# Will this change to a Trainium2 kernel pass its check?

The kernel runs 3 model parts in a row (vith, minicpm2, bitnet) on the 8 cores of one Trainium2 chip. It is written with Tile and Bass and kept as a source tree under src/, which a build step joins into one file. The check builds it, runs it in the instruction-level simulator with the race detector on, and compares the outputs with a reference. The source before the change passes.

## The change

~~~diff
--- a/src/common/consts.py
+++ b/src/common/consts.py
@@ -7,6 +7,7 @@
     arena.buf("ones", (P, P), BF16, first, last)
     arena.buf("ones32", (P, P), F32, first, last)
     arena.buf("power", (P, P), F32, first, last)
+    arena.buf("warm", (P, 512), BF16, first, last)
     arena.buf("causal", (P, P), BF16, first, last)
 def make(k):
     nc = k.nc
@@ -15,5 +16,6 @@
     nc.vector.memset(k.buf("ones")[:], 1.0)
     nc.vector.memset(k.buf("ones32")[:], 1.0)
     nc.vector.memset(k.buf("power")[:], -0.5)
+    nc.vector.memset(k.buf("warm")[:], 1.0)
     masks.make_causal_mask(nc, k.buf("causal")[:], NEVER)
 
--- a/src/common/matmul.py
+++ b/src/common/matmul.py
@@ -6,7 +6,7 @@
 def keep_warm(k, n):
     out = k.bank("sc", (128, 512))
     for _ in range(n):
-        k.nc.tensor.matmul(out, lhsT=k.buf("ident")[:], rhs=k.buf("box_A0")[:, :512], start=True, stop=True)
+        k.nc.tensor.matmul(out, lhsT=k.buf("ident")[:], rhs=k.buf("warm")[:], start=True, stop=True)
 def fold(nc, out, ident, parts):
     accumulate(nc, out, [(ident, p) for p in parts])
 
--- a/src/common/softmax.py
+++ b/src/common/softmax.py
@@ -5,6 +5,7 @@
     t: int
     h: int
     blocks: int
+    scores: object = None
     p: object = None
     pT: object = None
 def softmax(k, scores, p, total):
@@ -18,31 +19,44 @@
     it.pT = k.scratch((P, 4, P), BF16, "pT", 3)
     k.copy(it.pT[:, : it.blocks, :], ps)
 def attend(k, cfg, chunks, blocks_of, scores, values, out_of, done):
-    nc, heads, hd = k.nc, cfg.HEADS, cfg.HD
+    heads = cfg.HEADS
     items = [Item(t, h, blocks_of(t)) for t in chunks for h in range(heads)]
-    totals, accs = {}, {}
+    rows = {t: Rows(k, cfg, out_of(t)) for t in chunks}
+    def score(it):
+        it.scores = k.bank("sc", (P, it.blocks * P))
+        scores(it, it.scores)
+    score(items[0])
     for i in range(len(items) + 2):
+        if i + 1 < len(items):
+            score(items[i + 1])
         if i < len(items):
             it = items[i]
-            if it.h == 0:
-                totals[it.t] = k.scratch((P, heads), F32, "sm_total", 3)
-            ps = k.bank("sc", (P, it.blocks * P))
-            scores(it, ps)
             it.p = k.scratch((P, 512), BF16, "p", 3)
-            softmax(k, ps, it.p[:, : it.blocks * P], totals[it.t][:, it.h : it.h + 1])
+            softmax(k, it.scores, it.p[:, : it.blocks * P], rows[it.t].total(it.h))
         if 0 <= i - 1 < len(items):
             turn(k, items[i - 1])
         if i >= 2:
             it = items[i - 2]
-            if it.h == 0:
-                accs[it.t] = k.bank("ac", (P, heads, hd))
-            acc = accs[it.t]
-            for b in range(it.blocks):
-                nc.tensor.matmul(acc[:, it.h, :], lhsT=it.pT[:, b, :], rhs=values(it, b), start=b == 0, stop=b == it.blocks - 1)
+            rows[it.t].mix(it, values)
             if it.h == heads - 1:
-                inv = k.scratch((P, heads), F32, "sm_inv", 2)
-                nc.vector.reciprocal(inv[:], totals[it.t][:])
-                nc.vector.tensor_mul(out_of(it.t), acc, inv[:].unsqueeze(2).broadcast_to([P, heads, hd]))
                 done(it.t)
         yield
+class Rows:
+    def __init__(self, k, cfg, out):
+        self.k, self.heads, self.hd, self.out = k, cfg.HEADS, cfg.HD, out
+        self.totals = self.acc = None
+    def total(self, h):
+        if h == 0:
+            self.totals = self.k.scratch((P, self.heads), F32, "sm_total", 3)
+        return self.totals[:, h : h + 1]
+    def mix(self, it, values):
+        nc = self.k.nc
+        if it.h == 0:
+            self.acc = self.k.bank("ac", (P, self.heads, self.hd))
+        for b in range(it.blocks):
+            nc.tensor.matmul(self.acc[:, it.h, :], lhsT=it.pT[:, b, :], rhs=values(it, b), start=b == 0, stop=b == it.blocks - 1)
+        if it.h == self.heads - 1:
+            inv = self.k.scratch((P, self.heads), F32, "sm_inv", 2)
+            nc.vector.reciprocal(inv[:], self.totals[:])
+            nc.vector.tensor_mul(self.out, self.acc, inv[:].unsqueeze(2).broadcast_to([P, self.heads, self.hd]))
 
--- a/src/schedule.py
+++ b/src/schedule.py
@@ -55,15 +55,19 @@
     b_out_proj.load_gain(k)
     stream.issue(v_plan.LOADS)
     consts.make(k)
-    v_norm_in.normalize(k, 0)
-    v_norm_in.normalize_on_act(k, 1)
     v_norm_in.load_own_rows(k, pid)
+    stats = [v_norm_in.statistics(k, t) for t in A.range]
+    for t, (low, r) in zip(A.range, stats):
+        v_norm_in.apply(k, t, low, r)
+    stats = [v_norm_in.statistics(k, t) for t in B.range[:1]]
+    keep_warm(k, 12)
     v_norm_in.prepare(k)
     v_norm_in.turn(k, A)
-    v_norm_in.normalize(k, 2)
+    stats += [v_norm_in.statistics(k, t) for t in B.range[1:]]
+    for t, (low, r) in zip(B.range, stats):
+        v_norm_in.apply(k, t, low, r)
     vectors.turn(k)
     v_qkv.prepare(k)
-    v_norm_in.normalize(k, 3)
     run(v_qkv.run(k, A))
     v_norm_in.turn(k, B)
     small = chain(*(call(v_norm_in.turn_own_rows, k, g) for g in (A, B)), m_rope.make(k), call(b_rope.make, k))
@@ -107,17 +111,17 @@
     b_attention.send(k)
     m_handover.finish(k, B)
     run(m_handover.turn_rows(k, B))
-    keep_warm(k, 6)
+    keep_warm(k, 14)
     b_out_proj.project(k)
     b_out_proj.send(k)
     m_handover.send_rows(k, B)
     m_handover.store(k, A)
-    keep_warm(k, 8)
+    keep_warm(k, 16)
     b_out_proj.normalize(k)
     b_ffn.up(k)
     b_ffn.send(k)
     m_handover.store(k, B)
-    keep_warm(k, 8)
+    keep_warm(k, 16)
     b_ffn.down(k)
     b_ffn.output(k, k.outs[2])
 
--- a/src/vith/norm_in.py
+++ b/src/vith/norm_in.py
@@ -21,34 +21,22 @@
         for i, t in enumerate(g.range):
             rows = k.ins["vith_x"][bass.ds(pid * OWN + t * P, OWN), :]
             pool.dma_start(out=xs[i * OWN : (i + 1) * OWN, :], in_=rows)
-def root(k, var):
-    v = k.scratch((P, 1), F32, "norm_v", 2)
-    k.nc.vector.tensor_scalar_add(v[:], var, c.EPS)
-    r = k.scratch((P, 1), F32, "norm_r", 2)
-    k.nc.gpsimd.tensor_tensor(r[:], v[:], k.buf("power")[:, :1], ALU.pow)
-    return r
-def normalize(k, t):
-    nc, x, h, n = k.nc, k.buf("v_x")[:, t, :], k.buf("v_h")[:, t, :], c.D // PIECE
+def statistics(k, t):
+    nc, pool, x, n = k.nc, k.nc.gpsimd, k.buf("v_x")[:, t, :], c.D // PIECE
     stats = k.scratch((P, n, 6), F32, "ln_stats", 2)
     for i in range(n):
         nc.vector.bn_stats(stats[:, i, :], x[:, i * PIECE : (i + 1) * PIECE])
     mv = k.scratch((P, 2), F32, "ln_mv", 2)
     nc.vector.bn_aggr(mv[:], stats[:])
-    r = root(k, mv[:, 1:2])
-    nc.vector.tensor_scalar(h, x, mv[:, 0:1], r[:], ALU.subtract, ALU.mult)
-def normalize_on_act(k, t):
-    act, pool, x, h = k.nc.scalar, k.nc.gpsimd, k.buf("v_x")[:, t, :], k.buf("v_h")[:, t, :]
-    sums = k.scratch((P, 2), F32, "ln_sums", 1)
-    act.activation(h, x, ACT.Copy, accum_out=sums[:, 0:1])
-    low = k.scratch((P, 1), F32, "ln_low", 1)
-    pool.tensor_scalar_mul(low[:], sums[:, 0:1], -1.0 / c.D)
-    act.activation(h, x, ACT.Square, bias=low[:], accum_out=sums[:, 1:2])
-    r = k.scratch((P, 1), F32, "ln_r", 1)
-    pool.tensor_scalar(r[:], sums[:, 1:2], 1.0 / c.D, c.EPS, ALU.mult, ALU.add)
+    r = k.scratch((P, 1), F32, "ln_r", 4)
+    pool.tensor_scalar_add(r[:], mv[:, 1:2], c.EPS)
     pool.tensor_tensor(r[:], r[:], k.buf("power")[:, :1], ALU.pow)
-    bias = k.scratch((P, 1), F32, "ln_bias", 1)
-    pool.tensor_tensor(bias[:], low[:], r[:], ALU.mult)
-    act.activation(h, x, ACT.Identity, bias=bias[:], scale=r[:])
+    low = k.scratch((P, 1), F32, "ln_low", 4)
+    pool.tensor_tensor(low[:], mv[:, 0:1], r[:], ALU.mult)
+    pool.tensor_scalar_mul(low[:], low[:], -1.0)
+    return low, r
+def apply(k, t, low, r):
+    k.nc.scalar.activation(k.buf("v_h")[:, t, :], k.buf("v_x")[:, t, :], ACT.Identity, bias=low[:], scale=r[:])
 def turn(k, g):
     nc, h, hT, gb = k.nc, k.buf("v_h"), k.buf("v_hT"), k.buf("v_gb32")
     for i in range(c.TILES):
~~~

## Review

The diff gives a new arena buffer warm, the scores of one item taken ahead in attend, and scratch tags ln_r and ln_low with changed depths. Which lines of src/ define bank, scratch and buf, which call bank, and which call keep_warm and attend?

~~~text
$ grep -rnE 'def (bank|scratch|buf|copy|keep_warm|attend|place|free)\b|k\.bank\(|keep_warm\(|attend\(' src
src/minicpm2/rope.py:23:        ps = k.bank("tr", (P, CHUNKS, P), BF16)
src/minicpm2/rope.py:31:    other = k.bank("mm", (P, 2, g.tokens))
src/minicpm2/attention.py:22:    yield from softmax.attend(k, c, g.range, lambda t: t + 1, scores, lambda it, b: k.buf("m_v")[:, b, :], out_of, done)
src/minicpm2/ffn.py:10:        acc = k.bank("mm", (c.FF_P, 2, g.tokens))
src/minicpm2/qkv.py:10:    acc = k.bank("mm", (P, 2, g.tokens))
src/minicpm2/qkv.py:23:    acc = k.bank("mm", (c.HD, g.tokens))
src/minicpm2/qkv.py:28:    ps = k.bank("tr", (P, g.chunks, c.HD), BF16)
src/schedule.py:110:    keep_warm(k, 6)
src/schedule.py:115:    keep_warm(k, 8)
src/schedule.py:120:    keep_warm(k, 8)
src/common/down.py:7:        acc = k.bank("mm", (P, PAIR, tokens))
src/common/down.py:16:    acc = k.bank("mm", (P, tiles, mine))
src/common/transpose.py:7:        ps = k.bank(ring, (P, m, tokens), BF16)
src/common/transpose.py:16:        ps = k.bank(ring, (tokens, m * P), BF16)
src/common/output.py:5:    def place(t):
src/common/arena.py:38:    def buf(self, name, shape, dtype, first, last):
src/common/vectors.py:22:    turned = k.bank("tr", (P, P), BF16)
src/common/matmul.py:6:def keep_warm(k, n):
src/common/matmul.py:7:    out = k.bank("sc", (128, 512))
src/common/softmax.py:15:    ps = k.bank("tr", (P, it.blocks, P), BF16)
src/common/softmax.py:20:def attend(k, cfg, chunks, blocks_of, scores, values, out_of, done):
src/common/softmax.py:29:            ps = k.bank("sc", (P, it.blocks * P))
src/common/softmax.py:38:                accs[it.t] = k.bank("ac", (P, heads, hd))
src/common/norms.py:19:    out = k.bank("st", (P, n))
src/common/norms.py:23:    out = k.bank("st", (sq.shape[2], 1))
src/common/norms.py:35:    sums = k.bank("st", (P, tokens))
src/common/residual.py:9:    acc = k.bank("mm", (P, cfg.TILES, mix.shape[0]))
src/common/kernel.py:9:    def buf(self, name):
src/common/kernel.py:11:    def bank(self, ring, shape, dtype=F32):
src/common/kernel.py:13:    def scratch(self, shape, dtype, tag, bufs):
src/common/kernel.py:15:    def copy(self, out, in_):
src/vith/norm_in.py:55:        ps = k.bank(("tr", "ac", "st")[i % 3], (P, g.tokens), BF16)
src/vith/attention.py:20:    yield from softmax.attend(k, c, range(CHUNKS), lambda t: CHUNKS, scores, values, out_of, done)
src/vith/ffn.py:10:        acc = k.bank("mm", (P, g.tokens))
src/vith/qkv.py:9:    acc = k.bank("mm", (c.HD, c.HEADS, g.tokens))
src/vith/qkv.py:18:    acc = k.bank("mm", (P, g.chunks, c.COLS))
src/build.py:181:    def place(name):
src/bitnet/rope.py:13:    ps = k.bank("tr", (P, 2), BF16)
src/bitnet/attention.py:11:    ps = k.bank("tr", (P, n, SEQ), BF16)
src/bitnet/attention.py:18:    qk = k.bank("mm", (P, c.HEADS + KV, SEQ))
(51 lines in all)
~~~

The grep placed buf in src/common/arena.py:38, bank and scratch in src/common/kernel.py:9-15, attend in src/common/softmax.py:20 and keep_warm in src/common/matmul.py:6. From the new warm buffer of the diff: how does the arena choose its bytes, and how long do they live?

~~~text
$ cat -n src/common/arena.py | sed -n '1,75p'
1	import random
2	from dataclasses import dataclass
3	from src.common.dims import P, size
4	LIMIT = 189 * 1024
5	GRAIN = 64
6	ORDERS = 200
7	@dataclass
8	class Buffer:
9	    name: str
10	    shape: tuple
11	    dtype: object
12	    first: int
13	    last: int
14	    offset: int = -1
15	    @property
16	    def bytes(self):
17	        n = size(self.dtype)
18	        for d in self.shape[1:]:
19	            n *= d
20	        return -(-n // GRAIN) * GRAIN
21	    def meets(self, other):
22	        return self.first <= other.last and other.first <= self.last
23	def fit(order):
24	    done, offsets = [], {}
25	    for b in order:
26	        at = 0
27	        for o in sorted((o for o in done if o.meets(b)), key=lambda o: offsets[o.name]):
28	            if offsets[o.name] - at >= b.bytes:
29	                break
30	            at = max(at, offsets[o.name] + o.bytes)
31	        offsets[b.name] = at
32	        done.append(b)
33	    return offsets
34	class Arena:
35	    def __init__(self, stages):
36	        self.at = {s: i for i, s in enumerate(stages)}
37	        self.buffers, self.tiles, self.pool = {}, {}, None
38	    def buf(self, name, shape, dtype, first, last):
39	        assert name not in self.buffers and shape[0] <= P, name
40	        self.buffers[name] = Buffer(name, tuple(shape), dtype, self.at[first], self.at[last])
41	    def solve(self):
42	        rng, best = random.Random(1), None
43	        for n in range(ORDERS):
44	            noise = {b.name: 1 + (0.6 * rng.random() if n else 0) for b in self.buffers.values()}
45	            order = sorted(self.buffers.values(), key=lambda b: (-b.bytes * noise[b.name], b.first, b.name))
46	            offsets = fit(order)
47	            peak = max(offsets[b.name] + b.bytes for b in order)
48	            if best is None or peak < best[0]:
49	                best = (peak, offsets)
50	            if peak <= LIMIT:
51	                break
52	        self.peak = best[0]
53	        assert self.peak <= LIMIT, f"SBUF plan needs {self.peak} bytes"
54	        for b in self.buffers.values():
55	            b.offset = best[1][b.name]
56	    def open(self, pool):
57	        self.pool = pool
58	    def tile(self, name):
59	        if name not in self.tiles:
60	            b = self.buffers[name]
61	            self.tiles[name] = self.pool.tile(list(b.shape), b.dtype, name=name, tag=name, offset=b.offset)
62	        return self.tiles[name]
~~~

The grep listed the callers of keep_warm as src/schedule.py:110, 115 and 120, and the diff adds a fourth inside the schedule. Which steps stand before and after the fourth, and in which step names do the arena lifetimes run?

~~~text
$ cat -n src/schedule.py | sed -n '1,80p'
1	from src.bitnet import attention as b_attention
2	from src.bitnet import cache as b_cache
3	from src.bitnet import ffn as b_ffn
4	from src.bitnet import norm_in as b_norm_in
5	from src.bitnet import out_proj as b_out_proj
6	from src.bitnet import plan as b_plan
7	from src.bitnet import qkv as b_qkv
8	from src.bitnet import rope as b_rope
9	from src.common import consts, vectors
10	from src.common.exchange import Wire
11	from src.common.groups import A, B
12	from src.common.matmul import keep_warm
13	from src.common.stream import Stream
14	from src.common.weave import call, chain, run, spread, weave
15	from src.minicpm2 import attention as m_attention
16	from src.minicpm2 import ffn as m_ffn
17	from src.minicpm2 import handover as m_handover
18	from src.minicpm2 import norm_in as m_norm_in
19	from src.minicpm2 import out_proj as m_out_proj
20	from src.minicpm2 import plan as m_plan
21	from src.minicpm2 import qkv as m_qkv
22	from src.minicpm2 import rope as m_rope
23	from src.minicpm2.config import C as M
24	from src.vith import attention as v_attention
25	from src.vith import ffn as v_ffn
26	from src.vith import handover as v_handover
27	from src.vith import norm_in as v_norm_in
28	from src.vith import out_proj as v_out_proj
29	from src.vith import plan as v_plan
30	from src.vith import qkv as v_qkv
31	from src.vith.config import C as V
32	PHASES = [
33	    "start", "v_qkv", "v_attn", "v_out", "v_ffnA", "v_ffnB",
34	    "m_qkvA", "m_qkvB", "m_ffnA", "m_ffnA2", "m_ffnB", "m_ffnB2", "b_qkv", "b_attn", "b_out", "b_ffn", "end",
35	]
36	DRAM = {"y0": (V.T, V.D), "y1": (M.T, M.D)}
37	SENDS = 25
38	def program(k, stack):
39	    stream = Stream(k)
40	    vith_start(k, stream)
41	    k.wire = Wire(k, stack, SENDS, DRAM)
42	    keys = vith_middle(k, stream)
43	    vith_to_minicpm2(k, stream, keys)
44	    minicpm2_to_bitnet(k, stream)
45	    bitnet(k, stream)
46	def vith_start(k, stream):
47	    pid = k.nc.gpsimd.partition_id()
48	    v_norm_in.load(k)
49	    v_norm_in.load_gains(k)
50	    stream.issue(v_plan.QKV_LOADS)
51	    v_norm_in.load_bias(k)
52	    vectors.load(k)
53	    m_rope.load(k)
54	    b_rope.load(k)
55	    b_out_proj.load_gain(k)
56	    stream.issue(v_plan.LOADS)
57	    consts.make(k)
58	    v_norm_in.normalize(k, 0)
59	    v_norm_in.normalize_on_act(k, 1)
60	    v_norm_in.load_own_rows(k, pid)
61	    v_norm_in.prepare(k)
62	    v_norm_in.turn(k, A)
63	    v_norm_in.normalize(k, 2)
64	    vectors.turn(k)
65	    v_qkv.prepare(k)
66	    v_norm_in.normalize(k, 3)
67	    run(v_qkv.run(k, A))
68	    v_norm_in.turn(k, B)
69	    small = chain(*(call(v_norm_in.turn_own_rows, k, g) for g in (A, B)), m_rope.make(k), call(b_rope.make, k))
70	    run(weave(v_qkv.run(k, B), *spread(small, 2)))
71	def vith_middle(k, stream):
72	    b_cache.load_keys(k, stream)
73	    stream.issue(m_plan.LOADS[:4])
74	    run(v_attention.run(k))
75	    keys = b_cache.turn_keys(k)
76	    run(v_out_proj.project(k, A))
77	    run(weave(v_out_proj.normalize(k, A), *spread(keys, 1, times=3)))
78	    run(v_out_proj.project(k, B))
79	    run(weave(v_out_proj.normalize(k, B), *spread(keys, 1, times=3)))
80	    return keys
~~~

The arena places buffers by inclusive first and last stage and asserts a peak of 189 * 1024 bytes (lines 4, 21-33, 53); the schedule page showed the vith calls before the change, while the lines around 110-120 were not in it. From k.bank in the diff and kernel.py:11: where do the rings and scratch tiles come from?

~~~text
$ cat -n src/common/kernel.py | sed -n '1,40p'
1	from src.common.dims import BANK_F32, F32, P
2	class Kernel:
3	    def __init__(self, tc, ins, outs, arena, banks, small):
4	        self.tc, self.nc, self.outs = tc, tc.nc, outs
5	        self.ins = {name: t[:] for name, t in ins.items()}
6	        self.arena, self.banks, self.small = arena, banks, small
7	        self.turn = 0
8	        self.latest = None
9	    def buf(self, name):
10	        return self.arena.tile(name)
11	    def bank(self, ring, shape, dtype=F32):
12	        return self.banks.take(ring, shape, dtype)
13	    def scratch(self, shape, dtype, tag, bufs):
14	        return self.small.tile(list(shape), dtype, name=tag, tag=tag, bufs=bufs)
15	    def copy(self, out, in_):
16	        self.turn ^= 1
17	        if self.turn:
18	            self.latest = self.nc.vector.tensor_copy(out, in_)
19	        else:
20	            self.latest = self.nc.scalar.copy(out, in_)
~~~

Line 12 of src/common/kernel.py sends every bank request to self.banks.take and line 14 every scratch request to the small pool. How many banks has each ring, sc above all?

~~~text
$ grep -rnE '^.*$' src/common/banks.py
1:from concourse import bass
2:from src.common.dims import BANK_F32, F32, P
3:RINGS = {
4:    "mm": 3,
5:    "sc": 2,
6:    "tr": 1,
7:    "ac": 1,
8:    "st": 1,
9:}
10:assert sum(RINGS.values()) == 8
11:class Banks:
12:    def __init__(self, tc, stack):
13:        self.pools = {
14:            name: stack.enter_context(tc.tile_pool(name=f"psum_{name}", bufs=n, space=bass.MemoryType.PSUM))
15:            for name, n in RINGS.items()
16:        }
17:    def take(self, ring, shape, dtype=F32):
18:        cols = 1
19:        for d in shape[1:]:
20:            cols *= d
21:        wide = BANK_F32 if dtype == F32 else 2 * BANK_F32
22:        assert cols <= wide, shape
23:        v = self.pools[ring].tile([P, wide], dtype, name=ring, tag=ring)[: shape[0], :cols]
24:        if len(shape) == 3:
25:            v = v.rearrange("p (a b) -> p a b", a=shape[1])
26:        elif len(shape) == 4:
27:            v = v.rearrange("p (a b c) -> p a b c", a=shape[1], b=shape[2])
28:        return v
~~~

Ring sc has 2 banks and ac 1 (banks.py:4-9). Hazards: (1) both sc banks live in attend; (2) out_of(t) evaluated for every chunk up front in Rows; (3) norm scratch depths; (4) warm's bytes and lifetime. From the attend call at src/minicpm2/attention.py:22: what does out_of return or allocate?

~~~text
$ cat -n src/minicpm2/attention.py | sed -n '1,40p'
1	from src.common import softmax
2	from src.common.dims import CORES, P
3	from src.common.exchange import box, scatter_mix
4	from src.minicpm2.config import C as c
5	def query(k, h):
6	    rows = slice(c.HD, P) if h == 1 else slice(0, c.HD)
7	    q = k.buf("m_qB")[:] if h == 2 else k.buf("m_qA")[rows, :]
8	    return q, k.buf("m_kk")[rows, :]
9	def run(k, g):
10	    nc, mix = k.nc, k.buf(f"m_mix{g.name}")
11	    def scores(it, ps):
12	        q, key = query(k, it.h)
13	        here = slice(it.t * P, (it.t + 1) * P)
14	        nc.tensor.matmul(ps, lhsT=q[:, here], rhs=key[:, : (it.t + 1) * P], start=True, stop=False)
15	        nc.tensor.matmul(ps[:, here], lhsT=k.buf("ident")[:], rhs=k.buf("causal")[:], start=False, stop=True)
16	    def out_of(t):
17	        return mix[:, t - g.first, :].rearrange("p (h e) -> p h e", h=c.HEADS)
18	    def done(t):
19	        if t == g.range[-1]:
20	            out = box(k, f"{g.name}1", CORES, c.COLS)[: g.mine]
21	            scatter_mix(k, out, mix[:])
22	    yield from softmax.attend(k, c, g.range, lambda t: t + 1, scores, lambda it, b: k.buf("m_v")[:, b, :], out_of, done)
~~~

In src/minicpm2/attention.py lines 16-17 out_of returns a view of the mix arena buffer and takes no scratch, so the early call allocates no slot there. From the attend call at src/vith/attention.py:20: does out_of there take a scratch tile?

~~~text
$ cat -n src/vith/attention.py | sed -n '1,30p'
1	from src.common import softmax
2	from src.common.dims import CHUNKS, CORES, P
3	from src.common.exchange import box, scatter_mix
4	from src.common.groups import group_of
5	from src.vith.config import C as c
6	def run(k):
7	    v = k.buf("v_v")
8	    def scores(it, ps):
9	        q = k.buf("v_qT")[:, it.h, it.t * P : (it.t + 1) * P]
10	        k.nc.tensor.matmul(ps, lhsT=q, rhs=k.buf("v_kT")[:, it.h, :], start=True, stop=True)
11	    def values(it, b):
12	        return v[:, b, it.h * c.HD : (it.h + 1) * c.HD]
13	    def out_of(t):
14	        g = group_of(t)
15	        return k.buf(f"v_mix{g.name}")[:, t - g.first, :].rearrange("p (h e) -> p h e", h=c.HEADS)
16	    def done(t):
17	        g = group_of(t)
18	        if t == g.range[-1]:
19	            send(k, g)
20	    yield from softmax.attend(k, c, range(CHUNKS), lambda t: CHUNKS, scores, values, out_of, done)
21	def send(k, g):
22	    out = box(k, f"{g.name}1", CORES, c.COLS)[: g.mine]
23	    scatter_mix(k, out, k.buf(f"v_mix{g.name}")[:])
~~~

In src/vith/attention.py lines 13-15 out_of gives a view of v_mixA or v_mixB in the arena, with no scratch slot. From the diff hunk on the later keep_warm calls and the imported weave: are two attend generators, or attend and another taker of sc, ever interleaved while each holds score banks?

~~~text
$ cat -n src/schedule.py | sed -n '81,140p'
81	def vith_to_minicpm2(k, stream, keys):
82	    stream.depth = 6
83	    loads = [(2 + i, call(stream.issue, [load], True), 0) for i, load in enumerate(m_plan.LOADS[4:6])]
84	    run(weave(v_ffn.run(k, A), *spread(keys, 1, times=9), *loads))
85	    first = chain(call(v_handover.finish, k, A), m_norm_in.run(k, A))
86	    run(weave(v_ffn.run(k, B), *spread(first, 5)))
87	    qkv = chain(m_qkv.heads(k, A), call(v_handover.finish, k, B))
88	    run(weave(qkv, (2, call(stream.issue, m_plan.LOADS[6:], True), 0)))
89	    run(weave(m_attention.run(k, A), *spread(m_norm_in.run(k, B), 1), (3, v_handover.rows(k, A), 0)))
90	def minicpm2_to_bitnet(k, stream):
91	    run(weave(m_qkv.heads(k, B), (2, call(stream.issue, b_plan.LOADS[:3], True), 0)))
92	    run(m_out_proj.project(k, A))
93	    run(weave(m_attention.run(k, B), *spread(m_out_proj.normalize(k, A), 1), (6, v_handover.rows(k, B), 0)))
94	    second = m_out_proj.normalize(k, B)
95	    ffn = [(2, chain(m_out_proj.project(k, B), call(b_cache.load_values, k, stream)), 0), *spread(second, 3)]
96	    run(weave(m_ffn.run(k, A), *ffn, (11, call(stream.issue, b_plan.LOADS[3:4], True), 0)))
97	    first = chain(call(m_handover.finish, k, A), b_norm_in.run(k))
98	    ffn = [*spread(first, 6, times=4), (6, call(stream.issue, b_plan.LOADS[4:5], True), 0)]
99	    ffn += [(8, m_handover.turn_rows(k, A), 0), (9, call(b_norm_in.send_rows, k), 0)]
100	    ffn += [(11, chain(call(b_norm_in.in_order, k), call(b_qkv.run, k), call(b_qkv.send, k)), 0)]
101	    ffn += [(12, chain(call(stream.issue, b_plan.LOADS[5:], True), call(v_handover.store, k)), 0)]
102	    run(weave(m_ffn.run(k, B), *ffn))
103	def bitnet(k, stream):
104	    b_plan.load_down(k, stream)
105	    m_handover.send_rows(k, A)
106	    b_attention.run(k)
107	    b_attention.send(k)
108	    m_handover.finish(k, B)
109	    run(m_handover.turn_rows(k, B))
110	    keep_warm(k, 6)
111	    b_out_proj.project(k)
112	    b_out_proj.send(k)
113	    m_handover.send_rows(k, B)
114	    m_handover.store(k, A)
115	    keep_warm(k, 8)
116	    b_out_proj.normalize(k)
117	    b_ffn.up(k)
118	    b_ffn.send(k)
119	    m_handover.store(k, B)
120	    keep_warm(k, 8)
121	    b_ffn.down(k)
122	    b_ffn.output(k, k.outs[2])
~~~

Lines 89 and 93 of src/schedule.py weave m_attention.run with norm steps and v_handover.rows; no two attends stand in one weave there. At a yield attend now holds the unread scores of item i+1; the softmax of item i has by then been emitted. Which lines of src/ name sc or pass a ring, and in which stages do consts such as ident and power live?

~~~text
$ grep -rnE '"sc"|ring|transpose\.|def rows|def weave|def spread|_mix|v_h"|"v_x"|"power"|consts\.|first, last\)|def chain' src
src/main.py:14:    consts.plan(arena, schedule.PHASES[0], schedule.PHASES[-1])
src/minicpm2/handover.py:10:    yield from transpose.to_rows(k, k.buf(f"m_rows{g.name}"), k.buf(f"m_y{g.name}"))
src/minicpm2/plan.py:38:        a.buf(f"m_mix{g.name}", (P, g.chunks, c.COLS), BF16, attn, out)
src/minicpm2/plan.py:39:        a.buf(f"m_mixT{g.name}", (P, c.TILES, n), BF16, out, out)
src/minicpm2/attention.py:3:from src.common.exchange import box, scatter_mix
src/minicpm2/attention.py:10:    nc, mix = k.nc, k.buf(f"m_mix{g.name}")
src/minicpm2/attention.py:21:            scatter_mix(k, out, mix[:])
src/minicpm2/out_proj.py:7:    yield from residual.project(k, c, mix, k.buf("m_wo"), k.buf(f"m_mixT{g.name}"), k.buf(f"m_x{g.name}")[:], k.buf(f"m_x1{g.name}")[:])
src/schedule.py:57:    consts.make(k)
src/common/transpose.py:2:def to_columns(k, out, rows, n, ring="tr", strided=False):
src/common/transpose.py:7:        ps = k.bank(ring, (P, m, tokens), BF16)
src/common/transpose.py:12:def to_rows(k, out, cols, ring="tr"):
src/common/transpose.py:16:        ps = k.bank(ring, (tokens, m * P), BF16)
src/common/arena.py:38:    def buf(self, name, shape, dtype, first, last):
src/common/banks.py:5:    "sc": 2,
src/common/banks.py:17:    def take(self, ring, shape, dtype=F32):
src/common/banks.py:23:        v = self.pools[ring].tile([P, wide], dtype, name=ring, tag=ring)[: shape[0], :cols]
src/common/weave.py:5:def chain(*stages):
src/common/weave.py:16:def weave(main, *script):
src/common/weave.py:28:def spread(steps, first, every=1, times=100, count=1):
src/common/consts.py:4:def plan(arena, first, last):
src/common/consts.py:5:    arena.buf("ident", (P, P), BF16, first, last)
src/common/consts.py:6:    arena.buf("ident32", (P, P), F32, first, last)
src/common/consts.py:7:    arena.buf("ones", (P, P), BF16, first, last)
src/common/consts.py:8:    arena.buf("ones32", (P, P), F32, first, last)
src/common/consts.py:9:    arena.buf("power", (P, P), F32, first, last)
src/common/consts.py:10:    arena.buf("causal", (P, P), BF16, first, last)
src/common/consts.py:17:    nc.vector.memset(k.buf("power")[:], -0.5)
src/common/vectors.py:11:def plan(arena, first, last):
src/common/vectors.py:13:    arena.buf("vec", (P, P), F32, first, last)
src/common/matmul.py:7:    out = k.bank("sc", (128, 512))
src/common/exchange.py:11:def plan(arena, first, last):
src/common/exchange.py:13:        arena.buf(f"box_{name}", (p, cols), BF16, first, last)
src/common/exchange.py:14:    arena.buf(f"box_{SUMS}", (P, 8), F32, first, last)
src/common/exchange.py:53:def scatter_mix(k, out, src):
src/common/softmax.py:29:            ps = k.bank("sc", (P, it.blocks * P))
src/common/norms.py:12:    k.nc.gpsimd.tensor_tensor(r[:n], v[:n], k.buf("power")[:n, :1], ALU.pow)
src/common/norms.py:14:def spread(k, column):
src/common/residual.py:7:    transpose.to_columns(k, mixT, mix, n_in, strided=True)
src/common/kernel.py:11:    def bank(self, ring, shape, dtype=F32):
(69 lines in all)
~~~

That list was cut at 40 of 69 lines, yet it showed consts planned from the first to the last phase (main.py:14), and a ring argument in to_rows and to_columns, default tr. It did not print v_handover.rows nor the v_mix and v_h stages. Which callers of these two functions pass sc, and where do v_mix and v_h live?

~~~text
$ grep -rnE '"sc"|'"'"'sc'"'"'|to_rows\(|to_columns\(|v_mix|"v_h"|"v_x"|"m_rows|LIMIT|SMALL|tile_pool\(' src
src/main.py:26:        arena.open(stack.enter_context(tc.tile_pool(name="arena", bufs=1)))
src/main.py:27:        small = stack.enter_context(tc.tile_pool(name="small", bufs=2))
src/minicpm2/handover.py:10:    yield from transpose.to_rows(k, k.buf(f"m_rows{g.name}"), k.buf(f"m_y{g.name}"))
src/minicpm2/handover.py:12:    output.send_rows(k, k.buf(f"m_rows{g.name}")[:], g, "y1")
src/minicpm2/plan.py:45:        a.buf(f"m_rows{g.name}", (n, c.D), BF16, leave, "b_out")
src/common/transpose.py:2:def to_columns(k, out, rows, n, ring="tr", strided=False):
src/common/transpose.py:12:def to_rows(k, out, cols, ring="tr"):
src/common/arena.py:4:LIMIT = 189 * 1024
src/common/arena.py:50:            if peak <= LIMIT:
src/common/arena.py:53:        assert self.peak <= LIMIT, f"SBUF plan needs {self.peak} bytes"
src/common/banks.py:5:    "sc": 2,
src/common/banks.py:14:            name: stack.enter_context(tc.tile_pool(name=f"psum_{name}", bufs=n, space=bass.MemoryType.PSUM))
src/common/matmul.py:7:    out = k.bank("sc", (128, 512))
src/common/softmax.py:29:            ps = k.bank("sc", (P, it.blocks * P))
src/common/residual.py:7:    transpose.to_columns(k, mixT, mix, n_in, strided=True)
src/vith/handover.py:15:    yield from transpose.to_rows(k, out, k.buf(f"m_x{g.name}")[:, : c.TILES, :])
src/vith/norm_in.py:9:    nc, x = k.nc, k.buf("v_x")
src/vith/norm_in.py:31:    nc, x, h, n = k.nc, k.buf("v_x")[:, t, :], k.buf("v_h")[:, t, :], c.D // PIECE
src/vith/norm_in.py:40:    act, pool, x, h = k.nc.scalar, k.nc.gpsimd, k.buf("v_x")[:, t, :], k.buf("v_h")[:, t, :]
src/vith/norm_in.py:53:    nc, h, hT, gb = k.nc, k.buf("v_h"), k.buf("v_hT"), k.buf("v_gb32")
src/vith/norm_in.py:67:    transpose.to_columns(k, rows[:], k.buf(f"v_xs{g.name}")[:], c.TILES)
src/vith/plan.py:29:    a.buf("v_x", (P, CHUNKS, c.D), BF16, "start", "v_qkv")
src/vith/plan.py:30:    a.buf("v_h", (P, CHUNKS, c.D), BF16, "start", "v_qkv")
src/vith/plan.py:48:        a.buf(f"v_mix{g.name}", (P, g.chunks, c.COLS), BF16, "v_attn", "v_out")
src/vith/plan.py:49:        a.buf(f"v_mixT{g.name}", (P, c.TILES, n), BF16, "v_out", "v_out")
src/vith/attention.py:15:        return k.buf(f"v_mix{g.name}")[:, t - g.first, :].rearrange("p (h e) -> p h e", h=c.HEADS)
src/vith/attention.py:23:    scatter_mix(k, out, k.buf(f"v_mix{g.name}")[:])
src/vith/out_proj.py:7:    yield from residual.project(k, c, mix, k.buf("v_wo"), k.buf(f"v_mixT{g.name}"), k.buf(f"v_x{g.name}")[:], k.buf(f"v_x1{g.name}")[:])
src/bitnet/norm_in.py:16:    k.nc.gpsimd.tensor_copy(rows[:, :d], k.buf("m_rowsA")[:OWN, :])
src/bitnet/norm_in.py:17:    k.nc.gpsimd.tensor_copy(rows[:, d:], k.buf("m_rowsA")[:OWN, : c.D - d])
src/bitnet/attention.py:29:    cols = k.bank("sc", (PAST, c.HEADS, SEQ))
src/bitnet/attention.py:36:    rows = k.bank("sc", (HALF, 2, PAST + 1))
src/bitnet/cache.py:16:        ps = k.bank("sc", (P, RUN, P), BF16)
src/bitnet/out_proj.py:35:        ps = k.bank("sc", (P, step, c.T), BF16)
~~~

The arena peak is not shown, and warm's 1024 bytes stay open against arena.py:53. From the norm_in hunk and the grep hits at src/vith/norm_in.py:9, 53 and 67: which v_h chunks does turn read, and through which banks?

~~~text
$ cat -n src/vith/norm_in.py | sed -n '8,70p'
8	def load(k):
9	    nc, x = k.nc, k.buf("v_x")
10	    for t in range(CHUNKS):
11	        nc.sync.dma_start(out=x[:, t, :], in_=k.ins["vith_x"][t * P : (t + 1) * P, :])
12	def load_gains(k):
13	    names, gb = ("vith_g_a", "vith_b_a"), k.buf("v_gb")
14	    burst(k, "gains", gb, [(gb[:, i, :], k.ins[n].rearrange("(p k) -> p k", p=P)) for i, n in enumerate(names)], k.nc.scalar)
15	def load_bias(k):
16	    burst(k, "bias_v", k.buf("v_bv"), [(k.buf("v_bv")[:], k.ins["vith_b_v"].unsqueeze(0))], k.nc.sync)
17	def load_own_rows(k, pid):
18	    pool = k.nc.gpsimd
19	    for g in GROUPS:
20	        xs = k.buf(f"v_xs{g.name}")
21	        for i, t in enumerate(g.range):
22	            rows = k.ins["vith_x"][bass.ds(pid * OWN + t * P, OWN), :]
23	            pool.dma_start(out=xs[i * OWN : (i + 1) * OWN, :], in_=rows)
24	def root(k, var):
25	    v = k.scratch((P, 1), F32, "norm_v", 2)
26	    k.nc.vector.tensor_scalar_add(v[:], var, c.EPS)
27	    r = k.scratch((P, 1), F32, "norm_r", 2)
28	    k.nc.gpsimd.tensor_tensor(r[:], v[:], k.buf("power")[:, :1], ALU.pow)
29	    return r
30	def normalize(k, t):
31	    nc, x, h, n = k.nc, k.buf("v_x")[:, t, :], k.buf("v_h")[:, t, :], c.D // PIECE
32	    stats = k.scratch((P, n, 6), F32, "ln_stats", 2)
33	    for i in range(n):
34	        nc.vector.bn_stats(stats[:, i, :], x[:, i * PIECE : (i + 1) * PIECE])
35	    mv = k.scratch((P, 2), F32, "ln_mv", 2)
36	    nc.vector.bn_aggr(mv[:], stats[:])
37	    r = root(k, mv[:, 1:2])
38	    nc.vector.tensor_scalar(h, x, mv[:, 0:1], r[:], ALU.subtract, ALU.mult)
39	def normalize_on_act(k, t):
40	    act, pool, x, h = k.nc.scalar, k.nc.gpsimd, k.buf("v_x")[:, t, :], k.buf("v_h")[:, t, :]
41	    sums = k.scratch((P, 2), F32, "ln_sums", 1)
42	    act.activation(h, x, ACT.Copy, accum_out=sums[:, 0:1])
43	    low = k.scratch((P, 1), F32, "ln_low", 1)
44	    pool.tensor_scalar_mul(low[:], sums[:, 0:1], -1.0 / c.D)
45	    act.activation(h, x, ACT.Square, bias=low[:], accum_out=sums[:, 1:2])
46	    r = k.scratch((P, 1), F32, "ln_r", 1)
47	    pool.tensor_scalar(r[:], sums[:, 1:2], 1.0 / c.D, c.EPS, ALU.mult, ALU.add)
48	    pool.tensor_tensor(r[:], r[:], k.buf("power")[:, :1], ALU.pow)
49	    bias = k.scratch((P, 1), F32, "ln_bias", 1)
50	    pool.tensor_tensor(bias[:], low[:], r[:], ALU.mult)
51	    act.activation(h, x, ACT.Identity, bias=bias[:], scale=r[:])
52	def turn(k, g):
53	    nc, h, hT, gb = k.nc, k.buf("v_h"), k.buf("v_hT"), k.buf("v_gb32")
54	    for i in range(c.TILES):
55	        ps = k.bank(("tr", "ac", "st")[i % 3], (P, g.tokens), BF16)
56	        for j, t in enumerate(g.range):
57	            nc.tensor.transpose(ps[:, j * P : (j + 1) * P], h[:, t, i :: c.TILES], k.buf("ident")[:])
58	        gain, bias = gb[:, 0, i : i + 1], gb[:, 1, i : i + 1]
59	        if i % 5 < 3:
60	            nc.vector.tensor_scalar(hT[:, i, g.cols], ps, gain, bias, ALU.mult, ALU.add)
61	        else:
62	            nc.scalar.activation(hT[:, i, g.cols], ps, ACT.Identity, bias=bias, scale=gain)
63	def prepare(k):
64	    k.nc.vector.tensor_copy(k.buf("v_gb32")[:], k.buf("v_gb")[:])
65	def turn_own_rows(k, g):
66	    rows = k.scratch((P, c.TILES, g.mine), BF16, "pT", 3)
67	    transpose.to_columns(k, rows[:], k.buf(f"v_xs{g.name}")[:], c.TILES)
68	    bias = vectors.cols(k, "vith_b_o").unsqueeze(2).broadcast_to([P, c.TILES, g.mine])
69	    k.nc.gpsimd.tensor_add(k.buf(f"v_x{g.name}")[:], rows[:], bias)
~~~

norm_in.py:52-62 shows turn reading v_h of its own group only, through tr, ac and st, so the early statistics of B do not touch its input. From the diff's tags and removed functions: do any other lines use ln_r, ln_low, sm_total, root, normalize_on_act or the new names with another depth?

~~~text
$ grep -rnE '"ln_|"norm_[vr]|"sm_|"p", |"pT"|root\(|normalize_on_act|norm_in\.normalize|def (statistics|apply)\b|class Rows|"warm"|GROUPS =|^[AB] =|^A, B|Group\(' src
src/minicpm2/rope.py:21:        four = k.scratch((P, CHUNKS, 4, TURNED), BF16, "pT", 3)
src/minicpm2/ffn.py:16:        t = k.scratch((P, g.tokens), F32, "p", 3)[: c.FF_P, :]
src/minicpm2/qkv.py:14:    raw = k.scratch((P, 2, g.tokens), BF16, "pT", 3)
src/minicpm2/qkv.py:25:    cols = k.scratch((c.HD, g.tokens), BF16, "pT", 3)
src/schedule.py:58:    v_norm_in.normalize(k, 0)
src/schedule.py:59:    v_norm_in.normalize_on_act(k, 1)
src/schedule.py:63:    v_norm_in.normalize(k, 2)
src/schedule.py:66:    v_norm_in.normalize(k, 3)
src/common/groups.py:20:A, B = Group("A", 0, 2), Group("B", 2, 2)
src/common/groups.py:21:GROUPS = (A, B)
src/common/softmax.py:11:    low = k.scratch((P, 1), F32, "sm_low", 3)
src/common/softmax.py:18:    it.pT = k.scratch((P, 4, P), BF16, "pT", 3)
src/common/softmax.py:28:                totals[it.t] = k.scratch((P, heads), F32, "sm_total", 3)
src/common/softmax.py:31:            it.p = k.scratch((P, 512), BF16, "p", 3)
src/common/softmax.py:43:                inv = k.scratch((P, heads), F32, "sm_inv", 2)
src/common/norms.py:7:def inverse_root(k, sums, features, eps):
src/common/norms.py:9:    v = k.scratch((P, 1), F32, "norm_v", 2)
src/common/norms.py:11:    r = k.scratch((P, 1), F32, "norm_r", 2)
src/common/norms.py:28:    r = inverse_root(k, sum_squares(k, sq), features, eps)
src/vith/norm_in.py:24:def root(k, var):
src/vith/norm_in.py:25:    v = k.scratch((P, 1), F32, "norm_v", 2)
src/vith/norm_in.py:27:    r = k.scratch((P, 1), F32, "norm_r", 2)
src/vith/norm_in.py:32:    stats = k.scratch((P, n, 6), F32, "ln_stats", 2)
src/vith/norm_in.py:35:    mv = k.scratch((P, 2), F32, "ln_mv", 2)
src/vith/norm_in.py:37:    r = root(k, mv[:, 1:2])
src/vith/norm_in.py:39:def normalize_on_act(k, t):
src/vith/norm_in.py:41:    sums = k.scratch((P, 2), F32, "ln_sums", 1)
src/vith/norm_in.py:43:    low = k.scratch((P, 1), F32, "ln_low", 1)
src/vith/norm_in.py:46:    r = k.scratch((P, 1), F32, "ln_r", 1)
src/vith/norm_in.py:49:    bias = k.scratch((P, 1), F32, "ln_bias", 1)
src/vith/norm_in.py:66:    rows = k.scratch((P, c.TILES, g.mine), BF16, "pT", 3)
src/bitnet/norm_in.py:8:    x, h = k.scratch((P, c.TILES, OWN), BF16, "pT", 3), k.buf("b_h")[:]
src/bitnet/rope.py:17:    other = k.scratch((P, P), BF16, "pT", 3)
src/bitnet/attention.py:57:    half = k.scratch((HALF, 2, PAST), BF16, "p", 3)
src/bitnet/attention.py:59:    diag = k.scratch((HALF, 2, HALF), BF16, "p", 3)
src/bitnet/attention.py:66:    pT = k.scratch((PAST, c.HEADS, SEQ), BF16, "p", 3)
~~~

The last grep answers that ln_r, ln_low and sm_total have no other user, while norm_v and norm_r remain in common/norms.py; none of the new names was already defined. Groups A and B hold two chunks each, so four results fit depth 4. The arena peak was never printed and stays open. Does the changed kernel build and match the reference?

## Verdict

1. The change issues scores one item early, evaluates out_of early, moves the input norm of vith (src/vith/norm_in.py) to bn_stats plus Activation, and adds a warm buffer.
2. The main risk is ring sc (banks.py:5, two banks). Previously one score tile was taken and read per step. Now item i+1 is taken while i awaits softmax. At a yield, i+1 is unread. In the weaves at schedule.py:89 and 93, v_handover.rows uses tr; the other sc takers printed are keep_warm, bitnet attention, cache and out_proj, and schedule.py puts these outside attend. The ring holds.
3. Early out_of takes arena views, without scratch (vith/attention.py:13-15, minicpm2/attention.py:16-17); v_mix lives from v_attn.
4. Statistics keep four low and r tiles at most, depth 4; groups.py:20 gives two chunks per group. turn(A) reads A's chunks of v_h (norm_in.py:56-57), applied before; B is applied before turn(B).
5. Values: r = (var + EPS)^-0.5 and low = -mean * r, so the Activation yields (x - mean) * r.
6. warm is set in consts.make before the first keep_warm and lives through all phases (main.py:14), so arena.py:21-33 gives it separate bytes.
7. Open: warm adds 128 x 512 BF16, 1024 bytes per partition, against arena.py:53; the peak was not read. The solver tries up to 200 orders, so fitting is likely.

Forecast: passes.

## The check

~~~text
tile_stack_vith_minicpm2_bitnet.py: 48 modules, 1511 lines
Relative error of output 0 in the simulator: 3.507e-03
Relative error of output 1 in the simulator: 3.947e-03
Relative error of output 2 in the simulator: 6.971e-03
1 passed
~~~

## What the pass rests on

The changed kernel passed, with relative errors of 3.507e-03, 3.947e-03 and 6.971e-03, so the arena peak left open also fitted. The early score call in attend likely rests on the two sc banks of src/common/banks.py:5. Does the kernel stop with a deadlock at the build when sc has one bank, and the spare bank goes to st so that the sum in line 10 stays 8?

The second bank of ring sc lets attend take the scores of item i+1 while those of item i still await softmax. With one bank, the tile for items[1] needs the slot of items[0], whose softmax is emitted only after score(items[1]). The request then waits for a reader that stands behind it in program order, so Tile's scheduler should report a deadlock on a tile slot, likely in vith attention, which schedule.py:78 runs before minicpm2 attention. The st ring only gains a bank, and the total remains eight.

~~~diff
--- a/src/common/banks.py
+++ b/src/common/banks.py
@@ -2,10 +2,10 @@
 from src.common.dims import BANK_F32, F32, P
 RINGS = {
     "mm": 3,
-    "sc": 2,
+    "sc": 1,
     "tr": 1,
     "ac": 1,
-    "st": 1,
+    "st": 2,
 }
 assert sum(RINGS.values()) == 8
 class Banks:
~~~

Likely a deadlock at the build: Tile's scheduler should report a wait for a tile slot of ring sc, likely at the second score request in src/common/softmax.py, and the simulator should never start.

~~~text
tile_stack_vith_minicpm2_bitnet.py: 48 modules, 1511 lines
Relative error of output 0 in the simulator: 3.507e-03
Relative error of output 1 in the simulator: 3.947e-03
Relative error of output 2 in the simulator: 6.971e-03
1 passed
~~~

No: with one sc bank the kernel still passed with the same errors, so the second bank is no guard here, and a score request emitted before the preceding softmax did not deadlock here. The softmax reader likely runs on other engines. The next candidate is the order of apply for B before turn(B). How does lib treat a read of an unwritten tile in the run?

~~~text
$ grep -rnE 'uninitialized|potentially conflicting|never written|not been written|unwritten' lib/concourse
(library or docs, not printed)
~~~

The diff places the apply loop of B between turn(A) and vectors.turn, and turn reads v_h of its group at norm_in.py:57 of the old file. How do the changed lines of src/schedule.py stand between the first statistics and turn(B)?

~~~text
$ cat -n src/schedule.py | sed -n '55,76p'
55	    b_out_proj.load_gain(k)
56	    stream.issue(v_plan.LOADS)
57	    consts.make(k)
58	    v_norm_in.load_own_rows(k, pid)
59	    stats = [v_norm_in.statistics(k, t) for t in A.range]
60	    for t, (low, r) in zip(A.range, stats):
61	        v_norm_in.apply(k, t, low, r)
62	    stats = [v_norm_in.statistics(k, t) for t in B.range[:1]]
63	    keep_warm(k, 12)
64	    v_norm_in.prepare(k)
65	    v_norm_in.turn(k, A)
66	    stats += [v_norm_in.statistics(k, t) for t in B.range[1:]]
67	    for t, (low, r) in zip(B.range, stats):
68	        v_norm_in.apply(k, t, low, r)
69	    vectors.turn(k)
70	    v_qkv.prepare(k)
71	    run(v_qkv.run(k, A))
72	    v_norm_in.turn(k, B)
73	    small = chain(*(call(v_norm_in.turn_own_rows, k, g) for g in (A, B)), m_rope.make(k), call(b_rope.make, k))
74	    run(weave(v_qkv.run(k, B), *spread(small, 2)))
75	def vith_middle(k, stream):
76	    b_cache.load_keys(k, stream)
~~~

The grep pointed to bass_interp_rust.pyi:453-465, where the simulator's check on unwritten bytes, or another tensor's, is on by default; it did not show whether the build objects too. The read shows apply for B at src/schedule.py:67-68 and turn(B) at line 72. Does the kernel fail with a bad read when turn(B) stands before the statistics and apply of B's second chunk?

The change puts the writes of both B chunks of v_h in the apply loop at src/schedule.py:67-68, and their safety rests on turn(B), now at line 72, standing after that loop. With turn(B) moved ahead of line 66, the transposes in src/vith/norm_in.py read chunks 2 and 3 of v_h, whose buffer starts at the first phase and has there received A alone. The simulator's check on unwritten bytes should stop the run.

~~~diff
--- a/src/schedule.py
+++ b/src/schedule.py
@@ -63,13 +63,13 @@
     keep_warm(k, 12)
     v_norm_in.prepare(k)
     v_norm_in.turn(k, A)
+    v_norm_in.turn(k, B)
     stats += [v_norm_in.statistics(k, t) for t in B.range[1:]]
     for t, (low, r) in zip(B.range, stats):
         v_norm_in.apply(k, t, low, r)
     vectors.turn(k)
     v_qkv.prepare(k)
     run(v_qkv.run(k, A))
-    v_norm_in.turn(k, B)
     small = chain(*(call(v_norm_in.turn_own_rows, k, g) for g in (A, B)), m_rope.make(k), call(b_rope.make, k))
     run(weave(v_qkv.run(k, B), *spread(small, 2)))
 def vith_middle(k, stream):
~~~

Likely a bad read: the simulator should report an uninitialized read of v_h, chunk 2, at the transpose in turn of src/vith/norm_in.py, before any output is compared. A refusal by the build is less likely.

~~~text
tile_stack_vith_minicpm2_bitnet.py: 48 modules, 1511 lines
E   concourse.bass_interp.WorkerFailure: Worker process crashed during simulation: 1 (exit code 1), 2 (exit code 1), 3 (exit code 1), 4 (exit code 1), 5 (exit code 1), 6 (exit code 1), 7 (exit code 1), 8 (exit code 1)
E   Worker 1 raised bass_rust.NonfiniteError: tr_373 has 32768 nan elements, 100%
E   caused by RuntimeError: in instruction I-376: OpDebugInfo(OpDebugInfoData { op_name: None, tensorizer_id: None, filename: Some("tile_stack_vith_minicpm2_bitnet.py"), lineno: Some(1246), bass_funcname: Some("vith_norm_in__turn"), kernel_name: Some("test_tile_stack_vith_minicpm2_bitnet:timed_kernel"), 
E   (The other workers' errors are in this exception's `raised`, and on stderr.)
1 failed
~~~

## Why

In src/schedule.py the changed source emits the apply loop, which writes chunks 2 and 3 of v_h, before v_norm_in.turn(k, B), which transposes them. Moving that turn ahead of the loop, and so also ahead of vectors.turn and v_qkv's steps for A, ended the run with NonfiniteError: tr_373 was 100% nan in vith_norm_in__turn. The printed lines of the message name neither v_h nor the group. The runs do not isolate the early scores, the depth of ln_low and ln_r, or the place of warm.

The verdict was right, but the first try slipped in resting the early score call on two sc banks: with one sc bank, and two for st, the kernel passed with the same errors.

In these runs, turn(B) emitted after both chunks of B were normalized held, and turn(B) emitted before B's apply loop failed.

Read before the verdict: src/common/arena.py:1-75, src/schedule.py:1-80, src/common/kernel.py:1-40, src/minicpm2/attention.py:1-40, src/vith/attention.py:1-30, src/schedule.py:81-140, src/vith/norm_in.py:8-70.
